# Will this change to a Trainium2 kernel pass its check?

The kernel runs 3 model parts in a row (sana, mpt1b, qwenmoe) on the 8 cores of one Trainium2 chip. It is written with Tile and Bass and kept as a source tree under src/, which a build step joins into one file. The check builds it, runs it in the instruction-level simulator with the race detector on, and compares the outputs with a reference. The source before the change passes.

## The change

~~~diff
--- /dev/null
+++ b/src/common/acts.py
@@ -0,0 +1,5 @@
+LOG_EXP = "natural_log_exp_and_others"
+GELU = "gelu_apprx_tanh_and_others"
+def use(k, tables):
+    k.nc.scalar.preload_act_table_set(tables)
+
--- a/src/qwenmoe/project.py
+++ b/src/qwenmoe/project.py
@@ -1,3 +1,4 @@
+from src.common.exchange import arrival
 from src.common.kit import ACT, ALU, BF, P
 from src.common.norm import inverse_root
 from src.common.pe import chain, flip
@@ -11,10 +12,12 @@
     for name in ("cos", "sin"):
         source = i["qwenmoe_" + name][:, :].to_broadcast([TOKENS, 64])
         nc.scalar.dma_start(out=b["q." + name][:], in_=source).then_inc(k.sem("q.angles"), 16)
+    nc.sync.wait_ge(k.sem("red_v"), 2)
     nc.sync.dma_start(out=b["q.res"][:], in_=b["m.ys"][1:ROWS:2, 0, :]).then_inc(k.sem("q.res"), 16)
 def norm(k):
     nc, b, a = k.nc, k.buf, k.sem("rms_a")
     rows = b["m.y1"][0:ROWS, 0].rearrange("p r c -> p (r c)")
+    nc.scalar.wait_ge(arrival(k, "y1", 0), 16)
     nc.scalar.activation(b["q.z"][:], rows, ACT.Square, accum_out=b["q.ss"][:]).then_inc(a, 1)
     nc.scalar.wait_ge(a, 1)
     inverse_root(nc, b["q.root"][:], b["q.ln"][:], b["q.ss"][:], b["eps"][0:ROWS, EPS : EPS + 1], a, 1, scale=1.0 / DIM)
--- a/src/sana/ln_in.py
+++ b/src/sana/ln_in.py
@@ -1,4 +1,5 @@
 from src.common import ln_rows
+from src.common.arena import SIDE
 from src.common.kit import P
 from src.sana.config import B_A, DIM, G_A, LN_IN
 NORM = ln_rows.RowNorm("ln", 448, 0, LN_IN, (range(0, 6), range(6, 12), range(12, 18)), DIM, G_A, B_A)
@@ -11,5 +12,8 @@
 def normalize(k, t):
     ln_rows.normalize(k, NORM, t, k.buf["x"][:, t, :], k.buf["x"][:, t, :])
 def turn(k, t):
+    if t == 0:
+        for engine in (k.nc.scalar, k.nc.vector):
+            engine.wait_ge(k.free[SIDE], 1)
     ln_rows.turn(k, NORM, t, k.buf["x"][:, t, :], k.buf["h"][:, t])
 
--- a/src/sana/project.py
+++ b/src/sana/project.py
@@ -3,19 +3,20 @@
 from src.common.kit import ACT, BF, P
 from src.common.pe import chain, flip
 from src.common.stream import filled
-from src.sana.config import B_K, B_Q, B_V, BROW_PARTS, F_QUERY, GROUPS, HEAD_COLS, KV, QUERY
+from src.sana.config import B_K, B_O, B_Q, B_V, BROW_PARTS, COLS, F_QUERY, GROUPS, HEAD_COLS, KV, QUERY
 from src.sana.ln_in import NORM
 from src.sana.plan import HEAD_PARTS
-def load_rows(k, head0):
-    i, row = k.ins, k.buf["brow"]
-    at = 0
+def load_head_rows(k, head0):
+    row, at = k.buf["brow"], 0
     for name in ("sana_b_q", "sana_b_k", "sana_b_v"):
-        source = i[name][bass.ds(head0, HEAD_COLS)].unsqueeze(0)
-        k.nc.scalar.dma_start(out=row[0:1, at : at + HEAD_COLS], in_=source).then_inc(k.sem("brow"), 16)
+        source = k.ins[name][bass.ds(head0, HEAD_COLS)].unsqueeze(0)
+        k.nc.sync.dma_start(out=row[0:1, at : at + HEAD_COLS], in_=source).then_inc(k.sem("brow"), 16)
         at += HEAD_COLS
+def load_column_rows(k):
+    row, at = k.buf["brow"], B_O
     for name in ("sana_b_o", "sana_b_mup", "sana_b_mdown"):
-        k.nc.scalar.dma_start(out=row[0:1, at : at + 280], in_=i[name][:].unsqueeze(0)).then_inc(k.sem("brow"), 16)
-        at += 280
+        k.nc.scalar.dma_start(out=row[0:1, at : at + COLS], in_=k.ins[name][:].unsqueeze(0)).then_inc(k.sem("brow"), 16)
+        at += COLS
 def _pairs(k, t, weight, bias):
     h, w, b = k.buf["h"], k.buf[weight], k.buf
     pairs = [(h[:, t, c, :], w[:, c, :]) for c in range(17)]
--- a/src/schedule.py
+++ b/src/schedule.py
@@ -1,5 +1,5 @@
 from contextlib import ExitStack
-from src.common import consts, exchange, stream
+from src.common import acts, consts, exchange, stream
 from src.common.arena import open_arena, place
 from src.common.kit import Kit, P
 from src.mpt1b import alibi, attend, qkv
@@ -31,18 +31,15 @@
         place(k, m_plan.BUFFERS)
         place(k, q_plan.EARLY_BUFFERS)
         core = k.nc.sync.partition_id()
-        first = plan.loads(k, plan.first_column(k.nc.sync, core))
+        head0 = plan.first_column(k.nc.sync, core)
+        first = plan.loads(k, head0)
         m_first, m_ups = m_plan.loads(k)
         m_downs = m_plan.down_loads(k, (mpt.QKV[2], mpt.QKV[2], mpt.QKV[2] + 1, mpt.OUT[2]))
         q_early, q_loads = q_plan.early_loads(k), q_plan.loads(k)
         stream.place_loads(k, [*first, *m_first, *q_early, *m_ups, *m_downs])
         rows = [t[:] for t in (*k.buf.values(), *k.bank)]
-        place(k, m_plan.MLP_BUFFERS)
-        stream.place_loads(k, q_loads)
-        kept = ["m.h2T", "m.x1", *m_plan.MLP_BUFFERS, *(load[0] for load in (*m_ups, *m_downs, *q_loads))]
-        mlp = [t[:] for t in (*map(k.buf.get, kept), *k.bank[0:4])]
         with tc.tile_critical(name="rows", done={(k.sem("done.rows"), 1): rows}):
-            sana_loads(k, first, core)
+            sana_loads(k, first, core, head0)
             stream.issue(k, [*m_first, *q_early, *m_ups])
             sana(k)
             mpt_attention(k, core)
@@ -50,44 +47,55 @@
             k.nc.gpsimd.nop().then_inc(k.sem("done.rows"), 1)
         for t in range(4):
             k.nc.sync.dma_start(out=outs[0][t * P : (t + 1) * P, :], in_=k.buf["y0"][:, t].rearrange("p r c -> p (r c)"))
+        place(k, m_plan.MLP_BUFFERS)
+        place(k, q_plan.BUFFERS)
+        stream.place_loads(k, q_loads)
+        q_used = [*q_plan.BUFFERS, *(load[0] for load in (*q_early, *q_loads))]
+        kept = ["m.h2T", "m.x1", *m_plan.MLP_BUFFERS, *(load[0] for load in (*m_ups, *m_downs)), "ident", "ones", "cols", "eps", "q.delta", *q_used]
+        late = {n for n in q_used if n in ("q.mx", "q.mixO", "q.mixT", "q.ys", "q.y2", "q.pm")}
+        mlp = [t[:] for t in (*(k.buf[n] for n in kept if n not in late), *k.bank[0:6])]
         with tc.tile_critical(name="mlp", done={(k.sem("done.mlp"), 1): mlp}):
             stream.issue(k, q_loads)
             mpt_mlp(k)
             k.nc.gpsimd.nop().then_inc(k.sem("done.mlp"), 1)
         for t in range(3):
             k.nc.sync.dma_start(out=outs[1][t * P : (t + 1) * P, :], in_=k.buf["m.y1"][:, t].rearrange("p r c -> p (r c)"))
-        place(k, q_plan.BUFFERS)
-        kept = ["ident", "ones", "cols", "eps", "q.delta", "m.y1", "m.ys", *q_plan.BUFFERS, *(load[0] for load in (*q_early, *q_loads))]
-        decode = [t[:] for t in (*map(k.buf.get, kept), *k.bank[0:7])]
+        kept = ["ident", "q.delta", "q.pb", "q.pn", "q.v", "q.res", "q.V0", "q.V1", "q.wo", *late]
+        decode = [t[:] for t in (*map(k.buf.get, kept), *(k.bank[n] for n in (1, 2, 4, 6)))]
         with tc.tile_critical(name="decode", done={(k.sem("done.decode"), 1): decode}):
             qwen(k)
             k.nc.gpsimd.nop().then_inc(k.sem("done.decode"), 1)
         k.nc.sync.dma_start(out=outs[2][:, :], in_=k.buf["q.y2"][:].rearrange("t r c -> t (r c)"))
-def sana_loads(k, loads, core):
+def sana_loads(k, loads, core, head0):
     exchange.open_doors(k)
-    consts.load(k)
-    for t in range(4):
-        ln_in.load(k, t)
-        if t < 2:
-            stream.issue(k, loads[t : t + 1])
+    ln_in.load(k, 0)
+    project.load_head_rows(k, head0)
+    stream.issue(k, loads[0:1])
+    ln_in.load(k, 1)
+    stream.issue(k, loads[1:2])
+    ln_in.load(k, 2)
+    ln_in.load(k, 3)
     stream.issue(k, loads[2:3])
     out.load(k, core)
     stream.issue(k, loads[3:6])
-    project.load_rows(k, plan.first_column(k.nc.scalar, k.nc.scalar.partition_id()))
+    consts.load(k)
+    project.load_column_rows(k)
     alibi.load(k)
     keys.load(k)
 def sana(k):
+    acts.use(k, acts.LOG_EXP)
     state.clear(k)
     ln_mid.clear(k)
     up.clear(k)
-    consts.turn_vectors(k)
     ln_in.measure(k, 0)
     ln_in.normalize(k, 0)
     ln_in.measure(k, 1)
+    consts.turn_vectors(k)
+    ln_in.turn(k, 0)
     for t in range(4):
-        ln_in.turn(k, t)
         if t < 3:
             ln_in.normalize(k, t + 1)
+            ln_in.turn(k, t + 1)
         if t < 2:
             ln_in.measure(k, t + 2)
         project.keys_values(k, t)
@@ -118,11 +126,13 @@
     for t in range(1, 4):
         ln_mid.normalize(k, t)
         ln_mid.turn(k, t)
+    acts.use(k, acts.GELU)
     for t in range(4):
         up.step(k, t)
         if t:
             up.turn(k, t - 1)
     up.turn(k, 3)
+    acts.use(k, acts.LOG_EXP)
     for i in range(4):
         down.step(k, i)
 def mpt_attention(k, core):
@@ -130,11 +140,12 @@
         m_ln_in.keep_residual(k, i, core)
     m_ln_in.measure(k, 0)
     m_ln_in.normalize(k, 0)
+    m_ln_in.turn(k, 0)
     for i in range(3):
-        m_ln_in.turn(k, i)
         if i < 2:
             m_ln_in.measure(k, i + 1)
             m_ln_in.normalize(k, i + 1)
+            m_ln_in.turn(k, i + 1)
         qkv.step(k, i)
         if i:
             attend.score(k, i - 1)
@@ -159,24 +170,26 @@
         k.nc.gpsimd.wait_ge(exchange.arrival(k, "y0", t), 16)
     k.nc.gpsimd.wait_ge(k.sem("sent"), 16 * (SANA_SENDS + MPT_SENDS))
 def mpt_mlp(k):
+    acts.use(k, acts.GELU)
     for j in range(8):
         m_up.step(k, j)
-    for i in range(2):
-        m_down.step(k, i)
+    acts.use(k, acts.LOG_EXP)
+    q_project.load(k)
+    m_down.step(k, 0)
+    m_down.step(k, 1)
     m_down.reduce(k, 0)
     m_down.step(k, 2)
+    q_project.norm(k)
     m_down.reduce(k, 1)
+    q_project.project(k)
     m_down.reduce(k, 2)
+    q_project.rotate(k)
+    q_attend.score(k)
+    q_attend.soften(k)
     for i in range(3):
         k.nc.gpsimd.wait_ge(exchange.arrival(k, "y1", i), 16)
     k.nc.gpsimd.wait_ge(k.sem("sent"), 16 * (SANA_SENDS + MPT_SENDS + TAIL_SENDS))
 def qwen(k):
-    q_project.load(k)
-    q_project.norm(k)
-    q_project.project(k)
-    q_project.rotate(k)
-    q_attend.score(k)
-    q_attend.soften(k)
     q_attend.mix(k)
     q_attend.send(k)
     q_out.step(k)
~~~

## Review

The diff moves the Qwen decode front into the mlp block, places q_plan.BUFFERS before that block, adds activation table preloads and adds several waits. src/schedule.py is the file with the most hunks. Which buffers are placed when, and what order do the blocks rows, mlp and decode give at present?

~~~text
$ cat -n src/schedule.py | sed -n '1,80p'
1	from contextlib import ExitStack
2	from src.common import consts, exchange, stream
3	from src.common.arena import open_arena, place
4	from src.common.kit import Kit, P
5	from src.mpt1b import alibi, attend, qkv
6	from src.mpt1b import config as mpt
7	from src.mpt1b import down as m_down
8	from src.mpt1b import ln_in as m_ln_in
9	from src.mpt1b import ln_mid as m_ln_mid
10	from src.mpt1b import out as m_out
11	from src.mpt1b import plan as m_plan
12	from src.mpt1b import up as m_up
13	from src.qwenmoe import attend as q_attend
14	from src.qwenmoe import keys
15	from src.qwenmoe import out as q_out
16	from src.qwenmoe import plan as q_plan
17	from src.qwenmoe import project as q_project
18	from src.sana import down, ln_in, ln_mid, mix, out, plan, project, state, up
19	SANA_SENDS = 1 + 4 * 8
20	MPT_SENDS = 3 * 3
21	TAIL_SENDS = 3 * 2 + 1
22	def run(tc, ins, outs):
23	    with ExitStack() as stack:
24	        k = Kit(tc, ins, outs)
25	        open_arena(stack, k)
26	        consts.tables(k)
27	        alibi.table(k)
28	        keys.table(k)
29	        place(k, consts.BUFFERS)
30	        place(k, plan.BUFFERS)
31	        place(k, m_plan.BUFFERS)
32	        place(k, q_plan.EARLY_BUFFERS)
33	        core = k.nc.sync.partition_id()
34	        first = plan.loads(k, plan.first_column(k.nc.sync, core))
35	        m_first, m_ups = m_plan.loads(k)
36	        m_downs = m_plan.down_loads(k, (mpt.QKV[2], mpt.QKV[2], mpt.QKV[2] + 1, mpt.OUT[2]))
37	        q_early, q_loads = q_plan.early_loads(k), q_plan.loads(k)
38	        stream.place_loads(k, [*first, *m_first, *q_early, *m_ups, *m_downs])
39	        rows = [t[:] for t in (*k.buf.values(), *k.bank)]
40	        place(k, m_plan.MLP_BUFFERS)
41	        stream.place_loads(k, q_loads)
42	        kept = ["m.h2T", "m.x1", *m_plan.MLP_BUFFERS, *(load[0] for load in (*m_ups, *m_downs, *q_loads))]
43	        mlp = [t[:] for t in (*map(k.buf.get, kept), *k.bank[0:4])]
44	        with tc.tile_critical(name="rows", done={(k.sem("done.rows"), 1): rows}):
45	            sana_loads(k, first, core)
46	            stream.issue(k, [*m_first, *q_early, *m_ups])
47	            sana(k)
48	            mpt_attention(k, core)
49	            stream.issue(k, m_downs)
50	            k.nc.gpsimd.nop().then_inc(k.sem("done.rows"), 1)
51	        for t in range(4):
52	            k.nc.sync.dma_start(out=outs[0][t * P : (t + 1) * P, :], in_=k.buf["y0"][:, t].rearrange("p r c -> p (r c)"))
53	        with tc.tile_critical(name="mlp", done={(k.sem("done.mlp"), 1): mlp}):
54	            stream.issue(k, q_loads)
55	            mpt_mlp(k)
56	            k.nc.gpsimd.nop().then_inc(k.sem("done.mlp"), 1)
57	        for t in range(3):
58	            k.nc.sync.dma_start(out=outs[1][t * P : (t + 1) * P, :], in_=k.buf["m.y1"][:, t].rearrange("p r c -> p (r c)"))
59	        place(k, q_plan.BUFFERS)
60	        kept = ["ident", "ones", "cols", "eps", "q.delta", "m.y1", "m.ys", *q_plan.BUFFERS, *(load[0] for load in (*q_early, *q_loads))]
61	        decode = [t[:] for t in (*map(k.buf.get, kept), *k.bank[0:7])]
62	        with tc.tile_critical(name="decode", done={(k.sem("done.decode"), 1): decode}):
63	            qwen(k)
64	            k.nc.gpsimd.nop().then_inc(k.sem("done.decode"), 1)
65	        k.nc.sync.dma_start(out=outs[2][:, :], in_=k.buf["q.y2"][:].rearrange("t r c -> t (r c)"))
66	def sana_loads(k, loads, core):
67	    exchange.open_doors(k)
68	    consts.load(k)
69	    for t in range(4):
70	        ln_in.load(k, t)
71	        if t < 2:
72	            stream.issue(k, loads[t : t + 1])
73	    stream.issue(k, loads[2:3])
74	    out.load(k, core)
75	    stream.issue(k, loads[3:6])
76	    project.load_rows(k, plan.first_column(k.nc.scalar, k.nc.scalar.partition_id()))
77	    alibi.load(k)
78	    keys.load(k)
79	def sana(k):
80	    state.clear(k)
~~~

The answer: at present q_plan.BUFFERS are placed at line 59, after the mlp block, and the list of decode names m.y1 and m.ys. The diff places q_plan.BUFFERS before the mlp block, so Qwen tiles could lie on live bytes. Which offsets does src/qwenmoe/plan.py give them?

~~~text
$ cat -n src/qwenmoe/plan.py | sed -n '1,80p'
1	from src.common.kit import BF, F32, P
2	from src.mpt1b import config as mpt
3	from src.qwenmoe.config import CHUNKS, COLS, EXTRA, PAST, ROWS, TOKENS
4	from src.sana.config import KV
5	CORE = ("core_a", "core_b", "hbm")
6	SHARDS = {
7	    "qwenmoe_w_q": (None, CORE), "qwenmoe_w_k": (None, CORE), "qwenmoe_w_v": (None, CORE), "qwenmoe_w_o": (None, CORE),
8	    "qwenmoe_b_q": (CORE,), "qwenmoe_b_k": (CORE,), "qwenmoe_b_v": (CORE,),
9	    "qwenmoe_k_past": (None, CORE, None, None), "qwenmoe_v_past": (None, CORE, None, None),
10	}
11	EARLY_BUFFERS = {"q.delta": ("keep", 17504, (P, TOKENS, TOKENS), BF)}
12	BUFFERS = {
13	    "q.z": ("c", 0, (ROWS, 2048), BF),
14	    "q.h": ("c", 4096, (P, CHUNKS, ROWS), BF),
15	    "q.qk": ("c", 5120, (TOKENS, 4, 2, 64), F32),
16	    "q.v": ("c", 7168, (TOKENS, COLS), F32),
17	    "q.c": ("c", 8192, (TOKENS, 4, 2, 64), F32),
18	    "q.s": ("c", 10240, (TOKENS, 4, 2, 64), F32),
19	    "q.rot": ("c", 12288, (TOKENS, 4, 2, 64), F32),
20	    "q.qb": ("c", 14336, (TOKENS, COLS), BF),
21	    "q.qm": ("c", 14848, (P, 2, TOKENS, TOKENS), BF),
22	    "q.sc": ("b", 0, (TOKENS, 2, EXTRA), F32),
23	    "q.p": ("b", 2080, (TOKENS, 2, EXTRA), F32),
24	    "q.pb": ("b", 4160, (TOKENS, 2, PAST), BF),
25	    "q.pm": ("b", 5184, (P, 4, TOKENS, TOKENS), BF),
26	    "q.mx": ("b", 7232, (TOKENS, COLS), BF),
27	    "q.mixO": ("b", 7744, (P, 32), BF),
28	    "q.mixT": ("b", 7808, (P, 8, 32), BF),
29	    "q.ys": ("b", 8320, (TOKENS, COLS), BF),
30	    "q.y2": ("b", 8832, (TOKENS, 8, COLS), BF),
31	    "q.res": ("b", 12928, (TOKENS, COLS), BF),
32	    "q.prod": ("b", 16000, (TOKENS, 2, 128), F32),
33	    "q.ss": ("b", 13952, (ROWS, 1), F32),
34	    "q.ln": ("b", 13984, (ROWS, 1), F32),
35	    "q.root": ("b", 14016, (ROWS, 1), F32),
36	    "q.top": ("b", 14048, (TOKENS, 2), F32),
37	    "q.sum": ("b", 14080, (TOKENS, 2), F32),
38	    "q.inv": ("b", 14112, (TOKENS, 2), F32),
39	    "q.pn": ("b", 14144, (TOKENS, 2), F32),
40	    "q.brow": ("b", 14208, (1, 3 * COLS), BF),
41	    "q.cos": ("b", 15744, (TOKENS, 64), BF),
42	    "q.sin": ("b", 15872, (TOKENS, 64), BF),
43	}
44	def _chunks(source):
45	    return lambda slot: [(slot[:, :, :], source.rearrange("(c p) n -> p c n", p=P))]
46	def _cache(source):
47	    return lambda slot: [(slot[:, :, :], source.rearrange("b h (p s) e -> p (b h) (s e)", p=P))]
48	def cache_loads(k, which, slots, after):
49	    past = k.ins[f"qwenmoe_{which}_past"]
50	    name = which.upper()
51	    return [(f"q.{name}{j}", slots[j], (16, 256), _cache(past[8 * j : 8 * j + 8]), after[j]) for j in range(2)]
52	def early_loads(k):
53	    return cache_loads(k, "k", (0, 1), (KV + 6, KV + 7))
54	def loads(k):
55	    i, square = k.ins, (CHUNKS, COLS)
56	    projections = [(f"q.w{n}", 2 + j, square, _chunks(i[f"qwenmoe_w_{n}"][:, :]), mpt.UP + 2 * j + 1) for j, n in enumerate("qkvo")]
57	    return projections + cache_loads(k, "v", (6, 7), (mpt.DOWN + 11, mpt.DOWN + 11))
~~~

The answer: Qwen tiles take region c from 0 to 15872 and region b from 0 to beyond 16000, as lines 13-42 list. Sharing depends on the tiles that the other parts hold in these regions. Where does src/mpt1b/plan.py put m.ys, m.y1, m.h2T and MLP_BUFFERS?

~~~text
$ cat -n src/mpt1b/plan.py | sed -n '1,80p'
1	from src.common.kit import BF, F32, P
2	from src.mpt1b.config import CHUNKS, COLS, DIM, TILES
3	from src.sana.config import DOWN, KV, OUT, QUERY, UP
4	CORE = ("core_a", "core_b", "hbm")
5	SHARDS = {
6	    "mpt1b_w_q": (None, CORE), "mpt1b_w_k": (None, CORE), "mpt1b_w_v": (None, CORE), "mpt1b_w_o": (None, CORE),
7	    "mpt1b_g_m": (CORE,), "mpt1b_w_up": (None, CORE), "mpt1b_w_down": (CORE, None), "mpt1b_slope": (CORE,),
8	}
9	BUFFERS = {
10	    "m.h": ("a", 0, (P, TILES, CHUNKS, P), BF),
11	    "m.mixT": ("b", 4608, (P, TILES, CHUNKS, P), BF),
12	    "m.h2T": ("a", 0, (P, TILES, CHUNKS, P), BF),
13	    "m.res": ("keep", 4832, (P, TILES, COLS), BF),
14	    "m.x1": ("keep", 7072, (P, TILES, COLS), F32),
15	    "m.alibi": ("keep", 13120, (P, 2, 384), F32),
16	    "m.slope": ("keep", 16192, (P, 2), BF),
17	    "m.neg": ("keep", 17472, (P, 2), F32),
18	    "mmidst": ("keep", 16224, (P, TILES, 1, 6), F32),
19	    "mmidgot": ("keep", 16320, (P, TILES, 8, 6), F32),
20	    "mlnst": ("keep", 16896, (P, TILES, 4, 6), F32),
21	    "mlnmv": ("keep", 17184, (P, TILES, 2), F32),
22	    "mlntmp": ("keep", 17216, (P, TILES), F32),
23	    "mlnr": ("keep", 17248, (P, TILES), F32),
24	    "mmidmv": ("keep", 17280, (P, TILES, 2), F32),
25	    "mmidtmp": ("keep", 17312, (P, TILES), F32),
26	    "mmidr": ("keep", 17344, (P, TILES), F32),
27	    "m.max": ("keep", 17376, (P, 6), F32),
28	    "m.sum": ("keep", 17408, (P, 6), F32),
29	    "m.inv": ("keep", 17440, (P, 6), F32),
30	    "m.qkT": ("work", 0, (P, 4, TILES * P), BF),
31	    "m.v": ("work", 3072, (P, TILES, COLS), BF),
32	    "m.s": ("work", 4608, (P, 2, 384), F32),
33	    "m.p": ("work", 7680, (P, 2, 384), BF),
34	    "m.pT": ("work", 9216, (P, 2, 384), BF),
35	    "m.mixO": ("work", 10976, (P, TILES, COLS), BF),
36	    "m.zs": ("work", 14048, (P, 2, COLS), BF),
37	    "m.h2O": ("work", 15200, (P, TILES, COLS), BF),
38	    "m.z": ("work", 24736, (P, 2, DIM), BF),
39	    "m.gap": ("work", 24736, (P, 2, 384), F32),
40	    "m.qk": ("work", 32928, (P, 2, 512), BF),
41	}
42	MLP_BUFFERS = {
43	    "m.part": ("b", 0, (P, TILES, DIM), BF),
44	    "m.got": ("work", 24736, (P, 2, 8, COLS), BF),
45	    "m.y1": ("a", 0, (P, TILES, 8, COLS), BF),
46	    "m.ys": ("work", 12512, (P, TILES, COLS), BF),
47	    "m.hidT": ("work", 16736, (P, 8, TILES * P), BF),
48	    "m.total": ("work", 4608, (P, 2, COLS), F32),
49	}
50	def _chunks(source):
51	    return lambda slot: [(slot[:, :, :], source.rearrange("(c p) n -> p c n", p=P))]
52	def loads(k):
53	    i, square = k.ins, (CHUNKS, COLS)
54	    first = [(f"m.w{n}", 6 + j, square, _chunks(i[f"mpt1b_w_{n}"][:, :]), None) for j, n in enumerate("qkvo")]
55	    free = (QUERY + 3, OUT + 3, UP + 3, DOWN + 3)
56	    up = [(f"m.up{j}", 2 + j, square, _chunks(i["mpt1b_w_up"][:, COLS * j : COLS * (j + 1)]), free[j]) for j in range(4)]
57	    return first, up
58	def down_loads(k, last):
59	    w = k.ins["mpt1b_w_down"]
60	    return [(f"m.down{j}", 6 + j, (2, DIM), _chunks(w[COLS * j : COLS * (j + 1), :]), last[j]) for j in range(4)]
61	assert KV == 0
~~~

The answer: m.part begins at b 0, under q.sc (0), q.p (2080) and q.pb (4160), so overwriting m.part before it is consumed is the first hazard. The second is m.ys read by q.res under red_v at least 2; the third, m.y1 arrival. Who reads m.part and increments red_v in src/mpt1b/down.py?

~~~text
$ cat -n src/mpt1b/down.py | sed -n '1,70p'
1	from src.common.exchange import arrival, gather_rows, return_credit, scatter_columns
2	from src.common.kit import ALU, AX, P
3	from src.common.pe import chain
4	from src.common.stream import filled
5	from src.mpt1b.config import DOWN, UP
6	def step(k, i):
7	    nc, b = k.nc, k.buf
8	    if i == 0:
9	        for n in range(UP, UP + 8):
10	            nc.tensor.wait_ge(k.free[n % 4], n // 4 + 1)
11	    for c in range(4):
12	        n, cols = DOWN + 4 * i + c, slice(512 * c, 512 * (c + 1))
13	        if i == 0 and c == 0:
14	            for j in range(4):
15	                nc.tensor.wait_ge(filled(k, f"m.down{j}"), 16)
16	        nc.tensor.wait_ge(k.free[n % 4], n // 4)
17	        acc = k.bank[n % 4]
18	        pairs = [(b["m.hidT"][:, r, P * i : P * (i + 1)], b[f"m.down{r // 2}"][:, r % 2, cols]) for r in range(8)]
19	        chain(nc, acc[:, :], pairs).then_inc(k.full[n % 4], 1)
20	        out = b["m.part"][:, i, cols]
21	        if c % 2:
22	            nc.vector.wait_ge(k.full[n % 4], n // 4 + 1)
23	            nc.vector.tensor_copy(out, acc[:, :]).then_inc(k.free[n % 4], 1)
24	        else:
25	            nc.scalar.wait_ge(k.full[n % 4], n // 4 + 1)
26	            nc.scalar.copy(out, acc[:, :]).then_inc(k.free[n % 4], 1)
27	    for n in range(DOWN + 4 * i, DOWN + 4 * i + 4):
28	        nc.gpsimd.wait_ge(k.free[n % 4], n // 4 + 1)
29	    if i == 2:
30	        nc.gpsimd.wait_ge(k.sem("m.credit"), 16)
31	    scatter_columns(k, b["m.got"][:, i % 2], b["m.part"][:, i, :], arrival(k, "mpart", i))
32	def reduce(k, i):
33	    nc, b, v = k.nc, k.buf, k.sem("red_v")
34	    x1 = b["m.x1"][:, i, :]
35	    nc.vector.wait_ge(arrival(k, "mpart", i), 16)
36	    total = b["m.total"][:, i % 2, :]
37	    nc.vector.tensor_reduce(total, b["m.got"][:, i % 2].rearrange("p r f -> p f r"), AX.X, ALU.add).then_inc(v, 1)
38	    nc.vector.wait_ge(v, 2 * i + 1)
39	    nc.vector.tensor_tensor(b["m.ys"][:, i, :], total, x1, op=ALU.add).then_inc(v, 1)
40	    if i == 0:
41	        nc.gpsimd.wait_ge(v, 1)
42	        return_credit(k, "m.credit")
43	    nc.gpsimd.wait_ge(v, 2 * i + 2)
44	    gather_rows(k, b["m.y1"][:, i], b["m.ys"][:, i, :], arrival(k, "y1", i))
~~~

The answer: m.part row i is read by scatter_columns at line 31, and reduce puts red_v at 2 once m.ys row 0 is written, if nothing else increments red_v. Rows 0 and 1 lie under q.sc, q.p and q.pb. What do scatter_columns, gather_rows, return_credit and arrival signal, from the import in that file?

~~~text
$ cat -n src/common/exchange.py | sed -n '1,75p'
1	from src.common.kit import CORES
2	GROUP = [list(range(CORES))]
3	ARRIVED = 16
4	def arrival(k, what, t):
5	    return k.sem(f"got.{what}{t}")
6	def open_doors(k):
7	    k.nc.gpsimd.remote_sem_update_broadcast(k.sem("door"), k.sem("sent"), bir_kernel_barrier=GROUP)
8	def _send(k, dst, src, sem, **pattern):
9	    return k.nc.gpsimd.remote_dma_broadcast_einops(dst, src, remote_sem=sem, local_sem=k.sem("sent"), **pattern)
10	def gather_rows(k, dst, src, sem):
11	    _send(k, dst, src, sem, repeat="R p f -> S p R f")
12	def gather_rest(k, dst, src, sem):
13	    _send(k, dst, src, sem, repeat="R (h p) f -> S (R p) h f", sizes=dict(h=2))
14	def scatter_columns(k, dst, src, sem):
15	    _send(k, dst, src, sem, rearrange="R p (S f) -> S p R f")
16	def return_credit(k, name):
17	    k.nc.gpsimd.remote_sem_update_broadcast(k.sem(name), k.sem("sent"))
~~~

The exchange lines decide who has finished reading m.part; the other side is the writer of q.sc, q.p and q.pb. The diff runs q_attend.score and q_attend.soften inside mpt_mlp after m_down.reduce(2). Which engines write these tiles, and after which waits, in src/qwenmoe/attend.py?

~~~text
$ cat -n src/qwenmoe/attend.py | sed -n '1,75p'
1	from src.common.exchange import arrival, gather_rows
2	from src.common.kit import ACT, ALU, AX, BF, P
3	from src.common.pe import chain, flip
4	from src.common.stream import filled
5	from src.qwenmoe.config import COLS, F_MIX, F_PROBS, F_QUERY, HEAD, KEYS, MIX, PAST, SCALE, SCORE, TOKENS
6	def score(k):
7	    nc, b, v, m = k.nc, k.buf, k.sem("att_v"), F_QUERY
8	    bank = k.bank[4 + m % 3][:].bitcast(BF)
9	    nc.tensor.wait_ge(k.sem("rot_v"), 5)
10	    nc.tensor.wait_ge(k.free[4 + m % 3], m // 3)
11	    blocks = [b["q.qb"][:, HEAD * h : HEAD * (h + 1)] for h in range(2)]
12	    flip(nc, bank, blocks, b["ident"], pitch=TOKENS).then_inc(k.full[4 + m % 3], 1)
13	    nc.vector.wait_ge(k.sem("delta"), 16)
14	    nc.vector.wait_ge(k.full[4 + m % 3], m // 3 + 1)
15	    queries = bank[:, 0:32].rearrange("p (h b) -> p h b", h=2).unsqueeze(3).to_broadcast([P, 2, TOKENS, TOKENS])
16	    own = b["q.delta"][:].unsqueeze(1).to_broadcast([P, 2, TOKENS, TOKENS])
17	    nc.vector.tensor_tensor(b["q.qm"][:], queries, own, op=ALU.mult).then_inc(k.free[4 + m % 3], 1)
18	    nc.tensor.wait_ge(k.free[4 + m % 3], m // 3 + 1)
19	    for g in range(5, 8):
20	        m = KEYS + g
21	        nc.tensor.wait_ge(k.free[4 + m % 3], m // 3 + 1)
22	    for h in range(2):
23	        n = SCORE + h
24	        nc.tensor.wait_ge(k.free[n % 4], n // 4)
25	        pairs = [(b["q.qm"][:, h, s, :], b[f"q.K{s // 8}"][:, 2 * (s % 8) + h, :]) for s in range(TOKENS)]
26	        chain(nc, k.bank[n % 4][0:TOKENS, 0:PAST], pairs).then_inc(k.full[n % 4], 1)
27	    rot = b["q.rot"][:].rearrange("t g s e -> t g (s e)")
28	    for h in range(2):
29	        new = b["q.sc"][:, h, PAST : PAST + 1]
30	        nc.vector.tensor_tensor_reduce(b["q.prod"][:, h], rot[:, h], rot[:, 2 + h], SCALE, 0.0, ALU.mult, ALU.add, new).then_inc(v, 1)
31	    for h in range(2):
32	        n = SCORE + h
33	        nc.vector.wait_ge(k.full[n % 4], n // 4 + 1)
34	        nc.vector.tensor_scalar(b["q.sc"][:, h, 0:PAST], k.bank[n % 4][0:TOKENS, 0:PAST], SCALE, None, ALU.mult).then_inc(k.free[n % 4], 1)
35	    nc.vector.wait_ge(v, 2)
36	    for n in (SCORE, SCORE + 1):
37	        nc.vector.wait_ge(k.free[n % 4], n // 4 + 1)
38	    nc.vector.tensor_reduce(b["q.top"][:], b["q.sc"][:, :, 0 : PAST + 1], AX.X, ALU.max, negate=True).then_inc(v, 1)
39	def soften(k):
40	    nc, b, v, a = k.nc, k.buf, k.sem("att_v"), k.sem("att_a")
41	    nc.scalar.wait_ge(v, 3)
42	    for h in range(2):
43	        p, s = b["q.p"][:, h, 0 : PAST + 1], b["q.sc"][:, h, 0 : PAST + 1]
44	        nc.scalar.activation(p, s, ACT.Exp, bias=b["q.top"][:, h : h + 1], accum_out=b["q.sum"][:, h : h + 1]).then_inc(a, 1)
45	    nc.vector.wait_ge(a, 2)
46	    nc.vector.reciprocal(b["q.inv"][:], b["q.sum"][:]).then_inc(v, 1)
47	    nc.vector.wait_ge(v, 4)
48	    nc.vector.tensor_tensor(b["q.pn"][:], b["q.p"][:, :, PAST], b["q.inv"][:], op=ALU.mult).then_inc(v, 1)
49	    for h in range(2):
50	        nc.vector.tensor_scalar(b["q.pb"][:, h, :], b["q.p"][:, h, 0:PAST], b["q.inv"][:, h : h + 1], None, ALU.mult).then_inc(v, 1)
51	def mix(k):
52	    nc, b, m, n = k.nc, k.buf, F_PROBS, MIX
53	    bank = k.bank[4 + m % 3][:].bitcast(BF)
54	    nc.tensor.wait_ge(k.sem("att_v"), 7)
55	    nc.tensor.wait_ge(k.free[4 + m % 3], m // 3)
56	    blocks = [b["q.pb"][:, h, P * s : P * (s + 1)] for h in range(2) for s in range(2)]
57	    flip(nc, bank, blocks, b["ident"], pitch=TOKENS).then_inc(k.full[4 + m % 3], 1)
58	    nc.vector.wait_ge(k.full[4 + m % 3], m // 3 + 1)
59	    probs = bank[:, 0:64].rearrange("p (g b) -> p g b", g=4).unsqueeze(3).to_broadcast([P, 4, TOKENS, TOKENS])
60	    own = b["q.delta"][:].unsqueeze(1).to_broadcast([P, 4, TOKENS, TOKENS])
61	    nc.vector.tensor_tensor(b["q.pm"][:], probs, own, op=ALU.mult).then_inc(k.free[4 + m % 3], 1)
62	    nc.tensor.wait_ge(k.free[4 + m % 3], m // 3 + 1)
63	    for j in range(2):
64	        nc.tensor.wait_ge(filled(k, f"q.V{j}"), 16)
65	    nc.tensor.wait_ge(k.free[n % 4], n // 4)
66	    for h in range(2):
67	        pairs = [
68	            (b["q.pm"][:, 2 * h + s, t, :], b[f"q.V{t // 8}"][:, 2 * (t % 8) + h, P * s : P * (s + 1)])
69	            for t in range(TOKENS)
70	            for s in range(2)
71	        ]
72	        last = chain(nc, k.bank[n % 4][0:TOKENS, HEAD * h : HEAD * (h + 1)], pairs)
73	    last.then_inc(k.full[n % 4], 1)
74	    nc.vector.wait_ge(k.free[4 + m % 3], m // 3 + 1)
75	    nc.vector.wait_ge(k.full[n % 4], n // 4 + 1)
~~~

The answers: the exchange is sent by gpsimd with local_sem sent; score writes q.sc on vector, soften writes q.p on scalar (line 44) and q.pb on vector (line 50), with no wait on mpart or y1 there. Where do regions b, c, a and work lie, and what is SIDE, from the diff's import of src/common/arena.py?

~~~text
$ cat -n src/common/arena.py | sed -n '1,60p'
1	from concourse import mybir
2	from src.common.kit import F32, P
3	BASE = 16_512
4	REGIONS = {"ring": 103_680, "a": 18_432, "b": 18_432, "c": 17_920, "keep": 18_432, "work": 35_904}
5	ACC, FLIP, SIDE = (0, 1, 2, 3), (4, 5, 6), 7
6	def start_of(region):
7	    names = list(REGIONS)
8	    return BASE + sum(REGIONS[n] for n in names[: names.index(region)])
9	def open_arena(stack, k):
10	    nc = k.nc
11	    assert nc.sbuf_base <= BASE, nc.sbuf_base
12	    slab = nc.sbuf_tensor("arena", [P, BASE + sum(REGIONS.values()) - nc.sbuf_base], mybir.dt.uint8)
13	    stack.enter_context(slab)
14	    k.bank = [stack.enter_context(nc.psum_tensor(f"bank{b}", [P, 512], F32)) for b in range(8)]
15	    k.full = [k.sem(f"full{b}") for b in range(8)]
16	    k.free = [k.sem(f"free{b}") for b in range(8)]
17	def place(k, buffers):
18	    for name, (region, offset, shape, dtype) in buffers.items():
19	        size = dtype_size(dtype)
20	        for n in shape[1:]:
21	            size *= n
22	        assert offset % 32 == 0 and offset + size <= REGIONS[region], (name, offset, size)
23	        k.buf[name] = k.nc.alloc_sbuf_tensor_at(name, list(shape), dtype, offset=start_of(region) + offset)
24	def dtype_size(dtype):
25	    return 4 if dtype == F32 else 2
~~~

The arena lines settle the bases. The wait that the diff adds on red_v in q_project.load, and the new q_project.norm wait on y1, hold only if counts are reached by nothing else, and the late Qwen waits need their counters. Which lines of src touch red_v, free with SIDE, sent, m.credit, or the preload call?

~~~text
$ grep -rnE '"red_v"|SIDE|"sent"|"m\.credit"|preload|tensor_load|mpart|"c", |"b", [0-9]|"y1"|^(EXTRA|TOKENS|COLS|ROWS|KEYS|F_|SCORE|MIX|PAST)' src
src/mpt1b/down.py:30:        nc.gpsimd.wait_ge(k.sem("m.credit"), 16)
src/mpt1b/down.py:31:    scatter_columns(k, b["m.got"][:, i % 2], b["m.part"][:, i, :], arrival(k, "mpart", i))
src/mpt1b/down.py:33:    nc, b, v = k.nc, k.buf, k.sem("red_v")
src/mpt1b/down.py:35:    nc.vector.wait_ge(arrival(k, "mpart", i), 16)
src/mpt1b/down.py:42:        return_credit(k, "m.credit")
src/mpt1b/down.py:44:    gather_rows(k, b["m.y1"][:, i], b["m.ys"][:, i, :], arrival(k, "y1", i))
src/mpt1b/config.py:4:COLS = 256
src/mpt1b/config.py:11:TURN, SIDE_END = 2, 5
src/mpt1b/plan.py:11:    "m.mixT": ("b", 4608, (P, TILES, CHUNKS, P), BF),
src/mpt1b/plan.py:43:    "m.part": ("b", 0, (P, TILES, DIM), BF),
src/mpt1b/attend.py:1:from src.common.arena import SIDE
src/mpt1b/attend.py:9:    nc.tensor.wait_ge(k.free[SIDE], TURN + i + 1)
src/mpt1b/qkv.py:2:from src.common.arena import SIDE
src/mpt1b/qkv.py:23:        nc.scalar.wait_ge(k.full[SIDE], TURN + i - 1)
src/mpt1b/qkv.py:33:    nc.tensor.wait_ge(k.free[SIDE], TURN + i)
src/mpt1b/qkv.py:34:    bank = k.bank[SIDE][:].bitcast(BF)
src/mpt1b/qkv.py:35:    flip(nc, bank, [b["m.qk"][:, i % 2, P * g : P * (g + 1)] for g in range(4)], b["ident"]).then_inc(k.full[SIDE], 1)
src/mpt1b/qkv.py:36:    nc.vector.wait_ge(k.full[SIDE], TURN + i + 1)
src/mpt1b/qkv.py:38:    nc.vector.tensor_copy(out, bank[:, 0:512].rearrange("p (g f) -> p g f", g=4)).then_inc(k.free[SIDE], 1)
src/qwenmoe/config.py:1:TOKENS = 16
src/qwenmoe/config.py:4:COLS = 256
src/qwenmoe/config.py:6:PAST = 256
src/qwenmoe/config.py:8:ROWS = 32
src/qwenmoe/config.py:10:KEYS, RMS, F_QUERY, F_PROBS, F_MIX, FLIP_END = 46, 54, 55, 56, 57, 58
src/qwenmoe/config.py:14:EXTRA = 260
src/qwenmoe/plan.py:13:    "q.z": ("c", 0, (ROWS, 2048), BF),
src/qwenmoe/plan.py:14:    "q.h": ("c", 4096, (P, CHUNKS, ROWS), BF),
src/qwenmoe/plan.py:15:    "q.qk": ("c", 5120, (TOKENS, 4, 2, 64), F32),
src/qwenmoe/plan.py:16:    "q.v": ("c", 7168, (TOKENS, COLS), F32),
src/qwenmoe/plan.py:17:    "q.c": ("c", 8192, (TOKENS, 4, 2, 64), F32),
src/qwenmoe/plan.py:18:    "q.s": ("c", 10240, (TOKENS, 4, 2, 64), F32),
src/qwenmoe/plan.py:19:    "q.rot": ("c", 12288, (TOKENS, 4, 2, 64), F32),
src/qwenmoe/plan.py:20:    "q.qb": ("c", 14336, (TOKENS, COLS), BF),
src/qwenmoe/plan.py:21:    "q.qm": ("c", 14848, (P, 2, TOKENS, TOKENS), BF),
src/qwenmoe/plan.py:22:    "q.sc": ("b", 0, (TOKENS, 2, EXTRA), F32),
src/qwenmoe/plan.py:23:    "q.p": ("b", 2080, (TOKENS, 2, EXTRA), F32),
src/qwenmoe/plan.py:24:    "q.pb": ("b", 4160, (TOKENS, 2, PAST), BF),
src/qwenmoe/plan.py:25:    "q.pm": ("b", 5184, (P, 4, TOKENS, TOKENS), BF),
src/qwenmoe/plan.py:26:    "q.mx": ("b", 7232, (TOKENS, COLS), BF),
src/qwenmoe/plan.py:27:    "q.mixO": ("b", 7744, (P, 32), BF),
(83 lines in all)
~~~

The answers: b is one region, m.part row i starts at 4096 i, and red_v is named in down.py only among the printed lines (83 in all, so the list is cut); SIDE is bank 7. q.p head 1 ends at 2080+1040+257*4 = 4148, and q.pb fills 4160 to 5184, so both reach into m.part row 1. Does a later send on the queue order an earlier send's source read?

~~~text
$ grep -rnE '(remote|broadcast).*(order|queue|ring|source|FIFO|complet|local_sem)|same (queue|ring)|in order' docs
(library or docs, not printed)
~~~

The docs grep pointed to line 425 of the DMA page: within one queue of one DMA engine a later completion implies earlier reads ended, and line 427 names the completion semaphore as what an author has. Whether the check credits this is open. Does src/qwenmoe/project.py hold another wait, such as y1 1, ahead of soften?

~~~text
$ cat -n src/qwenmoe/project.py | sed -n '1,75p'
1	from src.common.kit import ACT, ALU, BF, P
2	from src.common.norm import inverse_root
3	from src.common.pe import chain, flip
4	from src.common.stream import filled
5	from src.qwenmoe.config import ANGLE_PARTS, BIAS_PARTS, CHUNKS, COLS, DIM, EPS, G_A, QK, RMS, ROWS, TOKENS, V
6	def load(k):
7	    nc, b, i = k.nc, k.buf, k.ins
8	    for j, name in enumerate("qkv"):
9	        source = i[f"qwenmoe_b_{name}"][:].unsqueeze(0)
10	        nc.scalar.dma_start(out=b["q.brow"][0:1, COLS * j : COLS * (j + 1)], in_=source).then_inc(k.sem("q.brow"), 16)
11	    for name in ("cos", "sin"):
12	        source = i["qwenmoe_" + name][:, :].to_broadcast([TOKENS, 64])
13	        nc.scalar.dma_start(out=b["q." + name][:], in_=source).then_inc(k.sem("q.angles"), 16)
14	    nc.sync.dma_start(out=b["q.res"][:], in_=b["m.ys"][1:ROWS:2, 0, :]).then_inc(k.sem("q.res"), 16)
15	def norm(k):
16	    nc, b, a = k.nc, k.buf, k.sem("rms_a")
17	    rows = b["m.y1"][0:ROWS, 0].rearrange("p r c -> p (r c)")
18	    nc.scalar.activation(b["q.z"][:], rows, ACT.Square, accum_out=b["q.ss"][:]).then_inc(a, 1)
19	    nc.scalar.wait_ge(a, 1)
20	    inverse_root(nc, b["q.root"][:], b["q.ln"][:], b["q.ss"][:], b["eps"][0:ROWS, EPS : EPS + 1], a, 1, scale=1.0 / DIM)
21	    nc.vector.wait_ge(a, 3)
22	    nc.vector.tensor_scalar(b["q.z"][:], rows, b["q.root"][:], None, ALU.mult).then_inc(k.sem("rms_z"), 1)
23	    bank = k.bank[4 + RMS % 3][:].bitcast(BF)
24	    nc.tensor.wait_ge(k.sem("rms_z"), 1)
25	    nc.tensor.wait_ge(k.free[4 + RMS % 3], RMS // 3)
26	    blocks = [b["q.z"][:, P * c : P * (c + 1)] for c in range(CHUNKS)]
27	    flip(nc, bank, blocks, b["ident"], pitch=ROWS).then_inc(k.full[4 + RMS % 3], 1)
28	    nc.vector.wait_ge(k.full[4 + RMS % 3], RMS // 3 + 1)
29	    gain = b["cols"][:, G_A : G_A + CHUNKS].unsqueeze(2).to_broadcast([P, CHUNKS, ROWS])
30	    turned = bank[:, 0 : CHUNKS * ROWS].rearrange("p (c t) -> p c t", c=CHUNKS)
31	    nc.vector.tensor_tensor(b["q.h"][:], turned, gain, op=ALU.mult).then_inc(k.free[4 + RMS % 3], 1)
32	def project(k):
33	    nc, b = k.nc, k.buf
34	    nc.tensor.wait_ge(k.free[4 + RMS % 3], RMS // 3 + 1)
35	    nc.tensor.wait_ge(k.sem("q.brow"), 16 * BIAS_PARTS)
36	    for n, names in ((QK, "qk"), (V, "v")):
37	        nc.tensor.wait_ge(k.free[n % 4], n // 4)
38	        for g, name in enumerate(names):
39	            nc.tensor.wait_ge(filled(k, "q.w" + name), 16)
40	            pairs = [(b["q.h"][:, c, 1:ROWS:2], b["q.w" + name][:, c, :]) for c in range(CHUNKS)]
41	            at = COLS * "qkv".index(name)
42	            pairs.append((b["ones"][0:1, 0:TOKENS], b["q.brow"][0:1, at : at + COLS]))
43	            last = chain(nc, k.bank[n % 4][0:TOKENS, COLS * g : COLS * (g + 1)], pairs)
44	        last.then_inc(k.full[n % 4], 1)
45	    nc.vector.wait_ge(k.full[QK % 4], QK // 4 + 1)
46	    flat = b["q.qk"][:].rearrange("t g s e -> t (g s e)")
47	    nc.vector.tensor_copy(flat, k.bank[QK % 4][0:TOKENS, :]).then_inc(k.free[QK % 4], 1)
48	    nc.scalar.wait_ge(k.full[V % 4], V // 4 + 1)
49	    nc.scalar.copy(b["q.v"][:], k.bank[V % 4][0:TOKENS, 0:COLS]).then_inc(k.free[V % 4], 1)
50	def rotate(k):
51	    nc, b, v = k.nc, k.buf, k.sem("rot_v")
52	    eight = lambda x: b[x][:].rearrange("t g s e -> t (g s) e")
53	    nc.vector.wait_ge(k.sem("q.angles"), 16 * ANGLE_PARTS)
54	    nc.vector.wait_ge(k.free[QK % 4], QK // 4 + 1)
55	    for out, angle in (("q.c", "q.cos"), ("q.s", "q.sin")):
56	        nc.vector.tensor_tensor(eight(out), eight("q.qk"), b[angle][:].unsqueeze(1).to_broadcast([TOKENS, 8, 64]), op=ALU.mult).then_inc(v, 1)
57	    nc.vector.wait_ge(v, 2)
58	    c, s, rot = b["q.c"], b["q.s"], b["q.rot"]
59	    nc.vector.tensor_tensor(rot[:, :, 0, :], c[:, :, 0, :], s[:, :, 1, :], op=ALU.subtract).then_inc(v, 1)
60	    nc.vector.tensor_tensor(rot[:, :, 1, :], c[:, :, 1, :], s[:, :, 0, :], op=ALU.add).then_inc(v, 1)
61	    nc.vector.wait_ge(v, 4)
62	    nc.vector.tensor_copy(b["q.qb"][:], rot[:, 0:2].rearrange("t g s e -> t (g s e)")).then_inc(v, 1)
~~~

The project lines settle the waits. For the writes at b 4096 to 4148 and 4160 to 5184, the simulator decides whether the read of m.part row 1 counts as ended by a later send's arrival. Which lines of lib/concourse treat queue order, joins or clocks for remote DMAs?

~~~text
$ grep -rnE '(race|vector.clock|happens).*(queue|ring|dma|DMA|remote)|(queue|ring|remote|DMA).*(race|clock|happens.before)' lib/concourse
(library or docs, not printed)
~~~

The answers: project.py has no wait on y1 1, so soften has no direct guard for m.part row 1. The library grep named lib/concourse/bass_interp_rust.pyi line 483, on the remote group a delivery belongs to, in the race detector's terms. Do its lines end a send's source read by its own completion, or also by later deliveries?

~~~text
$ cat -n lib/concourse/bass_interp_rust.pyi | sed -n '470,545p'
(library or docs, not printed)
~~~

The lines read describe what the issuing core's race detector keeps of a remote-DMA group, among it the number of directions and, per direction, the mask of the engines that carry it; they do not show whether a later send counts as proof. The overlap of q.p and q.pb with m.part row 1 therefore weighs most. Does the check report it as a data race?

## Verdict

1. The change runs Qwen norm, project, rotate, score and soften inside mpt_mlp; before, they followed the waits for y1 0 to 2 and sent at its end (schedule.py, diff).
2. q.res reads m.ys row 0: red_v at 2 follows its write (down.py:39). q.z reads m.y1 row 0: the added scalar wait on y1 0 covers it, and the vector follows through rms_a (project.py:21).
3. Region b: m.part (mpt1b/plan.py:43) has row i at 4096 i. q.sc at 0 lies in row 0. q.p at 2080, head 1, ends at 2080+1040+1028=4148; q.pb is 4160 to 5184 (qwenmoe/plan.py:22-24). Both enter row 1.
4. gpsimd sends row i from m.part (down.py:31), asynchronously. Row 0: y1 0 arrives from each core after its reduce 0 waited for mpart 0, so that read has ended.
5. Row 1: soften writes q.p and q.pb (attend.py:44, 50); its lines hold no wait on y1 1 or sent. mpart 1 and 2 arriving here prove the other cores' sends, not that this core's row 1 left. A peer sends row 2 after m.credit, before its reduce 1. DMA ring order might prove the read; whether the detector credits it stayed open.
6. Open: the SIDE waits in ln_in, Sana's bias loads, the preloads, and accumulator counts; likely sound, not read.
7. Step 5 weighs most: likely a data race on m.part row 1.

Forecast: data race.

## The check

~~~text
tile_stack_sana_mpt1b_qwenmoe.py: 40 modules, 1430 lines
E   concourse.bass_interp.WorkerRaceCondition: Worker process crashed during simulation: 1 (exit code 1), 2 (exit code 1), 3 (exit code 1), 5 (exit code 1), 6 (exit code 1), 7 (exit code 1)
E   Worker 1 raised bass_rust.RaceCondition: Single-core race (core 0)
E   WRITE(timed_kernel/q.p_2202) without proper synchronization with prior op READ(timed_kernel/m.part_2186) that updates sent to 704, but this WRITE only waited on sent >= 672. The prior op reads the source of core 0's remote-DMA group 43: 8 of 8 directions arrived; core 0 semaphore 214: arrival value 2, this WRITE is ordered after 16; core 4 semaphore 214: arrival value 16, this WRITE is ordered after 0; core 1 semaphore 214: arrival value 16, this WRITE is ordered after 0; core 7 semaphore 214: arrival value 16, this WRITE is ordered after 0; core 3 semaphore 214: arrival value 16, this WRITE is ordered after 0; core 2 semaphore 214: arrival value 16, this WRITE is ordered after 0; core 6 semaphore 214: arrival value 16, this WRITE is ordered after 0; core 5 semaphore 214: arrival value 16, this WRITE is ordered after 0 (semaphore values counted in increments since the start of the program).
E   Prior Instruction I-2523 :  PL RemoteDMABroadcastHostgenTriggerAnt wait:S[free0]>=17 out=[dt.bfloat16@timed_kernel/m.got_2187_set+2048:[[4096, 128], [1, 2048]]] in=[dt.bfloat16@timed_kernel/m.part_2186_set+2048:[[6144, 128], [1, 2048]]] contiguous_bytes=512 remote_sem=214 remote_sem_name=got.mpart1 local_sem_update=SyncUpdate(sync_type='semaphore', id=119, ant_name='sent', update_mode='sem-add-imm', update_value=16, update_reg=None) src_stride_d=512 src_stride_i=262144 src_stride_j=0 dst_stride_s=512 dst_stride_i=262144 dst_stride_j=0 dim_i=128 dim_j=1 dst_shared=False cce=0 cce_dtype=0 replica_group_size=8 port_peer_only=False  layer=timed_kernel
E   Current Instruction I-2750 : ACT Activation out=[dt.float32@timed_kernel/q.p_2202_set+260:[[520, 16], [1, 257]], dt.float32@timed_kernel/q.sum_2216_set+1:[[2, 16], [1, 1]]] in=[dt.float32@timed_kernel/q.sc_2201_set+260:[[520, 16], [1, 257]], dt.float32@timed_kernel/q.top_2215_set+1:[[2, 16], [1, 1]], 1, 0] func=ActivationFunctionType.Exp  update:S[att_a]++1 layer=timed_kernel
E   Prior READ AP: PhysicalAccessPattern(ap=[[6144, 128], [1, 256]], offset=2048, dtype=dt.bfloat16, dynamic_ap_info=None, memref='timed_kernel/m.part_2186', memsetref='timed_kernel/m.part_2186_set', shape_register=None, bass_ap=None)
E   Current WRITE AP: PhysicalAccessPattern(ap=[[520, 16], [1, 257]], offset=260, dtype=dt.float32, dynamic_ap_info=None, memref='timed_kernel/q.p_2202', memsetref='timed_kernel/q.p_2202_set', shape_register=None, bass_ap=None)
E   Shadow view of prior READ:1618
E   Shadow view of current WRITE:1867
E   Prior Instruction Traceback:
E     File "test_sim_stack_sana_mpt1b_qwenmoe.py", line 1161, in test_tile_stack_sana_mpt1b_qwenmoe
E       _rtest()
E     File "test_sim_stack_sana_mpt1b_qwenmoe.py", line 867, in test_tile_stack_sana_mpt1b_qwenmoe
E       _ret = tile_stack_sana_mpt1b_qwenmoe_kernel(tc, ins, outs)
E     File "src/main.py:8, in tile_stack_sana_mpt1b_qwenmoe_kernel
E       schedule__run(tc, ins, outs)
E     File "src/schedule.py:59, in schedule__run
E       schedule__mpt_mlp(k)
E     File "src/schedule.py:179, in schedule__mpt_mlp
E       mpt1b_down__step(k, 1)
E     File "src/mpt1b/down.py:31, in mpt1b_down__step
E       common_exchange__scatter_columns(k, b["m.got"][:, i % 2], b["m.part"][:, i, :], common_exchange__arrival(k, "mpart", i))
E     File "src/common/exchange.py:15, in common_exchange__scatter_columns
E       common_exchange___send(k, dst, src, sem, rearrange="R p (S f) -> S p R f")
E     File "src/common/exchange.py:9, in common_exchange___send
E       return k.nc.gpsimd.remote_dma_broadcast_einops(dst, src, remote_sem=sem, local_sem=k.sem("sent"), **pattern)
E     File "concourse/bass.py", line 830, in remote_dma_broadcast_einops
E   Current Instruction Traceback:
E     File "test_sim_stack_sana_mpt1b_qwenmoe.py", line 1161, in test_tile_stack_sana_mpt1b_qwenmoe
E       _rtest()
E     File "test_sim_stack_sana_mpt1b_qwenmoe.py", line 867, in test_tile_stack_sana_mpt1b_qwenmoe
E       _ret = tile_stack_sana_mpt1b_qwenmoe_kernel(tc, ins, outs)
E     File "src/main.py:8, in tile_stack_sana_mpt1b_qwenmoe_kernel
E       schedule__run(tc, ins, outs)
E     File "src/schedule.py:59, in schedule__run
E       schedule__mpt_mlp(k)
E     File "src/schedule.py:188, in schedule__mpt_mlp
E       qwenmoe_attend__soften(k)
E     File "src/qwenmoe/attend.py:44, in qwenmoe_attend__soften
E       nc.scalar.activation(p, s, common_kit__ACT.Exp, bias=b["q.top"][:, h : h + 1], accum_out=b["q.sum"][:, h : h + 1]).then_inc(a, 1)
E   caused by RuntimeError: in instruction I-2750: OpDebugInfo(OpDebugInfoData { op_name: None, tensorizer_id: None, filename: Some("tile_stack_sana_mpt1b_qwenmoe.py"), lineno: Some(813), bass_funcname: Some("qwenmoe_attend__soften"), kernel_name: Some("test_tile_stack_sana_mpt1b_qwenmoe:timed_kernel"), 
E   (The other workers' errors are in this exception's `raised`, and on stderr.)
1 failed
~~~

## Finding the cause

The verdict's answer is yes: the scalar write of q.p meets the send's read of m.part row 1, with core 0 ordered after 16 of got.mpart1 and the seven others after 0. The dead q.z at c 0 is a candidate home for q.p and q.pb. Where in src do q.z, q.p, q.pb and q.sc appear, and does another tile of c stay live?

~~~text
$ grep -rnE '"q\.(z|p|pb|sc)"|\("c", [0-9]' src
src/qwenmoe/project.py:21:    nc.scalar.activation(b["q.z"][:], rows, ACT.Square, accum_out=b["q.ss"][:]).then_inc(a, 1)
src/qwenmoe/project.py:25:    nc.vector.tensor_scalar(b["q.z"][:], rows, b["q.root"][:], None, ALU.mult).then_inc(k.sem("rms_z"), 1)
src/qwenmoe/project.py:29:    blocks = [b["q.z"][:, P * c : P * (c + 1)] for c in range(CHUNKS)]
src/qwenmoe/plan.py:13:    "q.z": ("c", 0, (ROWS, 2048), BF),
src/qwenmoe/plan.py:14:    "q.h": ("c", 4096, (P, CHUNKS, ROWS), BF),
src/qwenmoe/plan.py:15:    "q.qk": ("c", 5120, (TOKENS, 4, 2, 64), F32),
src/qwenmoe/plan.py:16:    "q.v": ("c", 7168, (TOKENS, COLS), F32),
src/qwenmoe/plan.py:17:    "q.c": ("c", 8192, (TOKENS, 4, 2, 64), F32),
src/qwenmoe/plan.py:18:    "q.s": ("c", 10240, (TOKENS, 4, 2, 64), F32),
src/qwenmoe/plan.py:19:    "q.rot": ("c", 12288, (TOKENS, 4, 2, 64), F32),
src/qwenmoe/plan.py:20:    "q.qb": ("c", 14336, (TOKENS, COLS), BF),
src/qwenmoe/plan.py:21:    "q.qm": ("c", 14848, (P, 2, TOKENS, TOKENS), BF),
src/qwenmoe/plan.py:22:    "q.sc": ("b", 0, (TOKENS, 2, EXTRA), F32),
src/qwenmoe/plan.py:23:    "q.p": ("b", 2080, (TOKENS, 2, EXTRA), F32),
src/qwenmoe/plan.py:24:    "q.pb": ("b", 4160, (TOKENS, 2, PAST), BF),
src/qwenmoe/attend.py:29:        new = b["q.sc"][:, h, PAST : PAST + 1]
src/qwenmoe/attend.py:34:        nc.vector.tensor_scalar(b["q.sc"][:, h, 0:PAST], k.bank[n % 4][0:TOKENS, 0:PAST], SCALE, None, ALU.mult).then_inc(k.free[n % 4], 1)
src/qwenmoe/attend.py:38:    nc.vector.tensor_reduce(b["q.top"][:], b["q.sc"][:, :, 0 : PAST + 1], AX.X, ALU.max, negate=True).then_inc(v, 1)
src/qwenmoe/attend.py:43:        p, s = b["q.p"][:, h, 0 : PAST + 1], b["q.sc"][:, h, 0 : PAST + 1]
src/qwenmoe/attend.py:48:    nc.vector.tensor_tensor(b["q.pn"][:], b["q.p"][:, :, PAST], b["q.inv"][:], op=ALU.mult).then_inc(v, 1)
src/qwenmoe/attend.py:50:        nc.vector.tensor_scalar(b["q.pb"][:, h, :], b["q.p"][:, h, 0:PAST], b["q.inv"][:, h : h + 1], None, ALU.mult).then_inc(v, 1)
src/qwenmoe/attend.py:56:    blocks = [b["q.pb"][:, h, P * s : P * (s + 1)] for h in range(2) for s in range(2)]
src/sana/plan.py:10:    "x": ("c", 0, (P, TILES, DIM), BF),
src/sana/plan.py:15:    "y0": ("c", 0, (P, TILES, 8, COLS), BF),
src/schedule.py:63:        kept = ["ident", "q.delta", "q.pb", "q.pn", "q.v", "q.res", "q.V0", "q.V1", "q.wo", *late]
~~~

The q.z grep decides the new place. The decode block of the diff holds banks 1, 2, 4 and 6 in its tile list. Which constants and bank uses do the Qwen files show?

~~~text
$ grep -rnE 'k\.bank|_END|SCORE|MIX|QK, V|EXTRA|Y_|= [0-9]+' src/qwenmoe
src/qwenmoe/config.py:1:TOKENS = 16
src/qwenmoe/config.py:2:DIM = 2048
src/qwenmoe/config.py:3:CHUNKS = 16
src/qwenmoe/config.py:4:COLS = 256
src/qwenmoe/config.py:5:HEAD = 128
src/qwenmoe/config.py:6:PAST = 256
src/qwenmoe/config.py:7:SCALE = 0.088388348
src/qwenmoe/config.py:8:ROWS = 32
src/qwenmoe/config.py:9:QK, V, SCORE, MIX, OUT, ACC_END = 69, 70, 71, 73, 74, 75
src/qwenmoe/config.py:10:KEYS, RMS, F_QUERY, F_PROBS, F_MIX, FLIP_END = 46, 54, 55, 56, 57, 58
src/qwenmoe/config.py:11:G_A = 60
src/qwenmoe/config.py:12:BIAS_PARTS, ANGLE_PARTS = 3, 2
src/qwenmoe/config.py:13:EPS = 1
src/qwenmoe/config.py:14:EXTRA = 260
src/qwenmoe/project.py:26:    bank = k.bank[4 + RMS % 3][:].bitcast(BF)
src/qwenmoe/project.py:46:            last = chain(nc, k.bank[n % 4][0:TOKENS, COLS * g : COLS * (g + 1)], pairs)
src/qwenmoe/project.py:50:    nc.vector.tensor_copy(flat, k.bank[QK % 4][0:TOKENS, :]).then_inc(k.free[QK % 4], 1)
src/qwenmoe/project.py:52:    nc.scalar.copy(b["q.v"][:], k.bank[V % 4][0:TOKENS, 0:COLS]).then_inc(k.free[V % 4], 1)
src/qwenmoe/plan.py:3:from src.qwenmoe.config import CHUNKS, COLS, EXTRA, PAST, ROWS, TOKENS
src/qwenmoe/plan.py:11:EARLY_BUFFERS = {"q.delta": ("keep", 17504, (P, TOKENS, TOKENS), BF)}
src/qwenmoe/plan.py:22:    "q.sc": ("b", 0, (TOKENS, 2, EXTRA), F32),
src/qwenmoe/plan.py:23:    "q.p": ("b", 2080, (TOKENS, 2, EXTRA), F32),
src/qwenmoe/attend.py:5:from src.qwenmoe.config import COLS, F_MIX, F_PROBS, F_QUERY, HEAD, KEYS, MIX, PAST, SCALE, SCORE, TOKENS
src/qwenmoe/attend.py:8:    bank = k.bank[4 + m % 3][:].bitcast(BF)
src/qwenmoe/attend.py:23:        n = SCORE + h
src/qwenmoe/attend.py:26:        chain(nc, k.bank[n % 4][0:TOKENS, 0:PAST], pairs).then_inc(k.full[n % 4], 1)
src/qwenmoe/attend.py:32:        n = SCORE + h
src/qwenmoe/attend.py:34:        nc.vector.tensor_scalar(b["q.sc"][:, h, 0:PAST], k.bank[n % 4][0:TOKENS, 0:PAST], SCALE, None, ALU.mult).then_inc(k.free[n % 4], 1)
src/qwenmoe/attend.py:36:    for n in (SCORE, SCORE + 1):
src/qwenmoe/attend.py:52:    nc, b, m, n = k.nc, k.buf, F_PROBS, MIX
src/qwenmoe/attend.py:53:    bank = k.bank[4 + m % 3][:].bitcast(BF)
src/qwenmoe/attend.py:72:        last = chain(nc, k.bank[n % 4][0:TOKENS, HEAD * h : HEAD * (h + 1)], pairs)
src/qwenmoe/attend.py:78:        last = nc.vector.scalar_tensor_tensor(b["q.mx"][:, cols], b["q.v"][:, cols], b["q.pn"][:, h : h + 1], k.bank[n % 4][0:TOKENS, cols], ALU.mult, ALU.add)
src/qwenmoe/attend.py:81:    nc, b, m, n = k.nc, k.buf, F_MIX, MIX
src/qwenmoe/attend.py:82:    bank = k.bank[4 + m % 3][:].bitcast(BF)
src/qwenmoe/attend.py:90:assert COLS == 2 * HEAD
src/qwenmoe/out.py:11:    acc = k.bank[n % 4][0:TOKENS, 0:COLS]
src/qwenmoe/keys.py:14:    bank = k.bank[4 + m % 3][:].bitcast(BF)
~~~

The answers: MIX 73 and OUT 74 give banks 1 and 2, F_PROBS 56 and F_MIX 57 banks 6 and 4, which the decode list holds; in c, x and y0 of Sana share q.z's bytes. The last use of q.z is the flip right after project.py:29, which lists its blocks. Does the check pass with q.p and q.pb in q.z's 4096 bytes?

The message names the scalar Exp of soften (attend.py:44), which writes q.p head 1, against the row 1 send's read of m.part (down.py:31). Head 1 spans b 3120 to 4148, and m.part row 1 begins at b 4096; q.pb at 4160 lies there too. got.mpart1 at 16 proves the incoming pieces and core 0's own one, but nothing orders the write after the seven other cores' arrivals. Row 0 is proved through y1 0, which each core sends after its reduce 0; row 1 has no such proof before soften. The change moved score and soften into mpt_mlp ahead of the waits on y1 and sent, which had ended every send before decode.

~~~diff
--- a/src/qwenmoe/plan.py
+++ b/src/qwenmoe/plan.py
@@ -20,8 +20,8 @@
     "q.qb": ("c", 14336, (TOKENS, COLS), BF),
     "q.qm": ("c", 14848, (P, 2, TOKENS, TOKENS), BF),
     "q.sc": ("b", 0, (TOKENS, 2, EXTRA), F32),
-    "q.p": ("b", 2080, (TOKENS, 2, EXTRA), F32),
-    "q.pb": ("b", 4160, (TOKENS, 2, PAST), BF),
+    "q.p": ("c", 0, (TOKENS, 2, EXTRA), F32),
+    "q.pb": ("c", 2080, (TOKENS, 2, PAST), BF),
     "q.pm": ("b", 5184, (P, 4, TOKENS, TOKENS), BF),
     "q.mx": ("b", 7232, (TOKENS, COLS), BF),
     "q.mixO": ("b", 7744, (P, 32), BF),
~~~

The check likely passes: q.p takes c 0 to 2080 and q.pb 2080 to 3104, inside q.z, whose flip has ended before att_v reaches 3. q.sc stays on m.part row 0, proved read through y1 0. A fault behind the first race would likely be another unfinished read in the moved part.

~~~text
tile_stack_sana_mpt1b_qwenmoe.py: 40 modules, 1430 lines
Relative error of output 0 in the simulator: 2.832e-03
Relative error of output 1 in the simulator: 4.246e-03
Relative error of output 2 in the simulator: 5.215e-03
1 passed
~~~

## Why

The change runs q_attend.soften in mpt_mlp before the closing gpsimd waits on y1 0 to 2 and sent. Its scalar Exp (attend.py:44) writes q.p, whose head 1 reached b 4148, while m.part row 1, the source of the send at down.py:31, begins at b 4096. The RaceCondition names that read and that write; the write is ordered after 16 of got.mpart1 on core 0, but after 0 on the seven other cores. With q.p and q.pb moved into q.z's bytes, the check passed; both moved together, so the run does not isolate q.pb. In these runs, q.p over m.part row 1 held where soften followed those closing waits and failed where it preceded them; the early soften held once q.p and q.pb left m.part's bytes.

Read before the verdict: src/schedule.py:1-80, src/qwenmoe/plan.py:1-80, src/mpt1b/plan.py:1-80, src/mpt1b/down.py:1-70, src/common/exchange.py:1-75, src/qwenmoe/attend.py:1-75, src/common/arena.py:1-60, src/qwenmoe/project.py:1-75, lib/concourse/bass_interp_rust.pyi:470-545.
